# Will this change to a Trainium2 kernel pass its check?

The kernel runs 3 model parts in a row (loftr, citri, dsdec) on the 8 cores of one Trainium2 chip. It is written with Tile and Bass and kept as a source tree under src/, which a build step joins into one file. The check builds it, runs it in the instruction-level simulator with the race detector on, and compares the outputs with a reference. The source before the change passes.

## The change

~~~diff
--- a/src/dsdec/load.py
+++ b/src/dsdec/load.py
@@ -14,8 +14,9 @@
 def early(k):
     return by_heads(k, "w_uk") + whole(k, "w_kv", "dsdec_w_kv") + halves(k, "w_qd", "dsdec_w_q")
 def middle(k):
-    return (by_heads(k, "w_uv") + halves(k, "w_gate", "dsdec_w_gate") + whole(k, "w_od", "dsdec_w_o")
-            + halves(k, "w_upd", "dsdec_w_up"))
+    return by_heads(k, "w_uv") + whole(k, "w_od", "dsdec_w_o")
+def late(k):
+    return halves(k, "w_gate", "dsdec_w_gate") + halves(k, "w_upd", "dsdec_w_up")
 def last(k):
     down, at, out = k.ins["dsdec_w_down"][:, :].rearrange("(r x) n -> x r n", r=8), 0, []
     for m, size in enumerate(PIECES):
--- a/src/schedule.py
+++ b/src/schedule.py
@@ -89,11 +89,11 @@
     gather(k, 3, k["land_m"][:, :, :], k["mixTd"][:, :, :].rearrange("p h t -> p (h t)"))
     y1 = [(k.outs[1][128 * r:128 * r + 256, :], k.rows1[r:r + 2].rearrange("r p f -> (r p) f")) for r in range(0, 8, 2)]
     k.stream.pause("land_m")
-    store(k, *y1[0])
+    k.stream.run("stream_last", dsdec_load.last(k))
     dsdec.out(k)
     gather(k, 4, k["land_x"][:, :, :], k["x2s16"][:, :])
     k.stream.pause("land_x")
-    for pair in y1[1:]:
+    for pair in y1:
         store(k, *pair)
     dsdec.ffn_up(k)
     gather(k, 5, k["land_h"][:, :, :], k["hidTd"][:, :, :].rearrange("p m t -> p (m t)"))
~~~

## Review

The diff removes the load of w_gate and w_upd from middle into a new function late, and adds a run named stream_last and moves the first y1 store in src/schedule.py. This look opens src/schedule.py around the hunk: who runs early, middle, late and last, and in what order with the pauses?

~~~text
$ cat -n src/schedule.py | sed -n '50,125p'
50	    taps.by_pool(k, 2)
51	    gather(k, 0, k["land_state"][:, :, :], k["part"][:, :])
52	    taps.by_pool(k, 3)
53	    k.stream.pause("land_state")
54	    up, down = loftr_load.weights(k, "w_mup", "w_mdown")
55	    lat = dsdec_load.cache(k)
56	    k.stream.run("stream_loftr2", [lat[3], up, down])
57	    k.stream.run("stream_citri", citri_load.weights(k))
58	    loftr.queries(k)
59	    taps.by_pool(k, 1)
60	    dsdec.turn_cache(k, "cache_a", range(0, 6), 9)
61	    loftr.middle(k)
62	    rows_from_first(k, 2, k["x48"][:, :, :].rearrange("p c t -> p (c t)"), k["x48s"][:, :, :].rearrange("p c t -> p (c t)"))
63	    rows_to_first(k, 4, [(lambda r: k.rows0[r], k["y0a"][:, :]), (lambda r: k.tail0[r], k["y0b"][0:32, :])], [k.rows0, k.tail0])
64	    for odd in range(2):
65	        k.nc.scalar.dma_start(out=k["y0p"][64 * odd:64 * odd + 64, :], in_=k["y0a"][odd::2, :])
66	    k.stream.run("stream_query", dsdec_load.early(k) + lat[4:] + citri_load.scale(k))
67	    citri.hidden(k)
68	    gather(k, 1, k["land_hsum"][:, :], k["msg_hsum"][:, :], "R p f -> S (R p) f")
69	    dsdec.fill(k, "hT1", "sqT", "q32", "p32")
70	    rows_from_first(k, 3, k["y48"][:, :, :].rearrange("p c t -> p (c t)"), k["y48s"][:, :, :].rearrange("p c t -> p (c t)"), last=True)
71	    k.stream.pause("y48")
72	    k.stream.run("stream_gate", dsdec_load.middle(k))
73	def last_layer(k):
74	    dsdec.turn_uk(k)
75	    dsdec.query(k)
76	    dsdec.fill(k, "xs", "mixTd", "hidTd")
77	    scatter(k, 0, k["land_q"][:, :, :], k["msg_q"][:, :, :])
78	    scatter(k, 1, k["land_k"][:, :, :], k["kvs"][:, :], "R (S j) f -> S j R f")
79	    dsdec.wait_for_queries(k)
80	    k.stream.pause("land_q")
81	    k.stream.run("stream_late", dsdec_load.last(k))
82	    store(k, k.outs[0][0:1024, :], k.rows0.rearrange("r p f -> (r p) f"))
83	    store(k, k.outs[0][1024:1280, :], k.tail0.rearrange("r p f -> (r p) f"))
84	    dsdec.score(k)
85	    rows_to_first(k, 7, [(lambda r: k.rows1[r, 0::2, :], k["y1"][0:64, :]), (lambda r: k.rows1[r, 1::2, :], k["y1"][64:128, :])], [k.rows1])
86	    dsdec.attend(k)
87	    scatter(k, 2, k["land_c"][:, :, :], k["msg_c"][:, :, :])
88	    dsdec.values(k)
89	    gather(k, 3, k["land_m"][:, :, :], k["mixTd"][:, :, :].rearrange("p h t -> p (h t)"))
90	    y1 = [(k.outs[1][128 * r:128 * r + 256, :], k.rows1[r:r + 2].rearrange("r p f -> (r p) f")) for r in range(0, 8, 2)]
91	    k.stream.pause("land_m")
92	    store(k, *y1[0])
93	    dsdec.out(k)
94	    gather(k, 4, k["land_x"][:, :, :], k["x2s16"][:, :])
95	    k.stream.pause("land_x")
96	    for pair in y1[1:]:
97	        store(k, *pair)
98	    dsdec.ffn_up(k)
99	    gather(k, 5, k["land_h"][:, :, :], k["hidTd"][:, :, :].rearrange("p m t -> p (m t)"))
100	    dsdec.ffn_down(k)
101	    gather(k, 6, k["land_y"][:, :, :], k["ys"][:, :], last=True)
102	    out = k.outs[2][:, :].rearrange("t (r h c) -> h t r c", r=8, h=2)
103	    for half, engine in enumerate((k.nc.sync, k.nc.scalar)):
104	        engine.dma_start(out=out[half], in_=k["land_y"][64 * half:64 * half + 48, :, :])
~~~

The order is: early at line 66, middle at line 72 as stream_gate, last at line 81 as stream_late, and no printed line calls late; the hunk adds a second run of last as stream_last and leaves line 81. This look asks where src names the gate and up weights, the stream names, and any caller of late.

~~~text
$ grep -rnE 'w_gate|w_upd|stream_late|stream_last|stream_gate|\blate\b|w_downd?\b|def pause|PIECES' src
src/citri/pool.py:14:        m = chain(k, parts[:, c, :], [(k[f"w_down{i // 4}"][:, i % 4, 128 * c:128 * c + 128], k["parts"][:, :, i])
src/citri/mlp.py:46:            m = nc.tensor.matmul(out, k["hidc"][:, i, :], k[f"w_down{i // 4}"][:, i % 4, cols], start=False,
src/citri/plan.py:8:    out += [Slot(f"w_down{i}", (128, 4, 1024), BF16, "cdown", 8192 * i, "load", "pool") for i in range(4)]
src/citri/load.py:5:    out += [(f"w_down{i}", k[f"w_down{i}"][:, :, :], down[:, 4 * i:4 * i + 4, :]) for i in range(4)]
src/main.py:13:        "dsdec_w_gate": (None, ALL),
src/main.py:15:        "dsdec_w_down": (None, ALL),
src/schedule.py:72:    k.stream.run("stream_gate", dsdec_load.middle(k))
src/schedule.py:81:    k.stream.run("stream_late", dsdec_load.last(k))
src/common/stream.py:18:    def pause(self, landing):
src/dsdec/config.py:13:PIECES = (128, 128, 96)
src/dsdec/plan.py:9:                                                      ("w_gate", HID, "diag", 0, "up", "ffn_up"),
src/dsdec/plan.py:10:                                                      ("w_upd", HID, "wa", 14592, "conv", "ffn_up")) for i in range(2)]
src/dsdec/plan.py:20:        Slot("w_downd", (128, 8, 3, SLICE), BF16, "cdown", 0, "kept", "ffn_down"),
src/dsdec/run.py:70:    with Section(k, "dsdec_up", pe="ones ident land_x h2Td w_gate0 w_gate1 w_upd0 w_upd1 fold small hidd b2 b3 b4 b5 b6 b7",
src/dsdec/run.py:76:    with Section(k, "dsdec_down", pe="ones land_h w_downd b1 b7", dve="ys x2s b1") as s:
src/dsdec/ffn.py:5:from src.dsdec.config import CHUNKS, EPS, HID, PAD, PART, PIECES, WIDTH
src/dsdec/ffn.py:37:        for n, w in enumerate(("w_gate", "w_upd")):
src/dsdec/ffn.py:49:    for n, size in enumerate(PIECES):
src/dsdec/ffn.py:54:    s.dve(v.tensor_copy(k["hidTd"][0:PIECES[2], 2, :], ps[0:PIECES[2], 2, :]))
src/dsdec/ffn.py:59:        for n, size in enumerate(PIECES):
src/dsdec/ffn.py:62:                                     k["w_downd"][0:size, r, n, PART * half:PART * half + PART], start=r + n == 0,
src/dsdec/cache.py:5:PIECES = [(b, c) for b in range(SEQS) for c in range(0, LATC, 2)] + [(0, LATC), (2, LATC)]
src/dsdec/cache.py:7:    nc, (b, c) = k.nc, PIECES[i]
src/dsdec/cache.py:33:        (b, c), engine = PIECES[i], engines[n % len(engines)]
src/dsdec/load.py:1:from src.dsdec.config import PIECES, ROT, SEQS
src/dsdec/load.py:17:    return (by_heads(k, "w_uv") + halves(k, "w_gate", "dsdec_w_gate") + whole(k, "w_od", "dsdec_w_o")
src/dsdec/load.py:18:            + halves(k, "w_upd", "dsdec_w_up"))
src/dsdec/load.py:20:    down, at, out = k.ins["dsdec_w_down"][:, :].rearrange("(r x) n -> x r n", r=8), 0, []
src/dsdec/load.py:21:    for m, size in enumerate(PIECES):
src/dsdec/load.py:22:        out.append(("w_downd", k["w_downd"][0:size, :, m, :], down[at:at + size]))
~~~

This look asks what halves, whole and last in src/dsdec/load.py, the file of the first hunk, produce and which tiles they fill.

~~~text
$ cat -n src/dsdec/load.py | sed -n '1,40p'
1	from src.dsdec.config import PIECES, ROT, SEQS
2	def halves(k, slot, name):
3	    source = k.ins[name][:, :].rearrange("(h c p) n -> h p c n", h=2, p=128)
4	    return [(f"{slot}{i}", k[f"{slot}{i}"][:, :, :], source[i]) for i in range(2)]
5	def cache(k):
6	    lat = k.ins["dsdec_lat_past"][:, :, :].rearrange("b (p s) c -> b p s c", p=128)
7	    rot = k.ins["dsdec_rot_past"][:, :, :].rearrange("(i t) (p s) c -> t i p s c", t=2, p=128)
8	    pairs = [("rot", k["rot"][:, i, :, ROT * t:ROT * t + ROT], rot[t, i]) for i in range(SEQS // 2) for t in range(2)]
9	    return [(f"lat{b}", k[f"lat{b}"][:, :, :], lat[b]) for b in range(SEQS)] + pairs
10	def by_heads(k, slot):
11	    return [(slot, k[slot][:, :, :, :], k.ins["dsdec_" + slot][:, :, :].rearrange("(c p) h e -> p c h e", p=128))]
12	def whole(k, slot, name):
13	    return [(slot, k[slot][:, :, :], k.ins[name][:, :].rearrange("(c p) n -> p c n", p=128))]
14	def early(k):
15	    return by_heads(k, "w_uk") + whole(k, "w_kv", "dsdec_w_kv") + halves(k, "w_qd", "dsdec_w_q")
16	def middle(k):
17	    return (by_heads(k, "w_uv") + halves(k, "w_gate", "dsdec_w_gate") + whole(k, "w_od", "dsdec_w_o")
18	            + halves(k, "w_upd", "dsdec_w_up"))
19	def last(k):
20	    down, at, out = k.ins["dsdec_w_down"][:, :].rearrange("(r x) n -> x r n", r=8), 0, []
21	    for m, size in enumerate(PIECES):
22	        out.append(("w_downd", k["w_downd"][0:size, :, m, :], down[at:at + size]))
23	        at += size
24	    return out
25	def constants(k):
26	    out = [("turns", k["turns"][:, i, :], k.ins[name][0:1, :].to_broadcast([128, 32]))
27	           for i, name in enumerate(("dsdec_cos", "dsdec_sin"))]
28	    row = k.ins["dsdec_g_c"][:].rearrange("(r c) -> r c", r=1)
29	    return out + [("g_c", k["g_c"][:, :], row.to_broadcast([SEQS, 512]))]
~~~

The grep shows no caller of late in src, and lines 16-18 of src/dsdec/load.py are the lone loader of w_gate and w_upd there; src/dsdec/ffn.py line 37 still names them. src/common/stream.py line 18 defines pause. This look asks what run does with a repeated w_downd.

~~~text
$ cat -n src/common/stream.py | sed -n '1,60p'
1	RING = 4
2	class Stream:
3	    def __init__(self, k):
4	        self.k, self.next = k, 0
5	        self.ring = [k.tc.alloc_semaphore(f"stream_{i}") for i in range(RING)]
6	    def run(self, name, loads):
7	        k, engine = self.k, self.k.nc.sync
8	        done, count = {}, {}
9	        with k.tc.tile_critical(name=name, done=done):
10	            for slot, out, source in loads:
11	                sem = self.ring[self.next % RING]
12	                self.next += 1
13	                if sem.name in count:
14	                    engine.wait_ge(sem, count[sem.name])
15	                engine.dma_start(out=out, in_=source).then_inc(sem, 16)
16	                count[sem.name] = count.get(sem.name, 0) + 16
17	                done.setdefault((sem, count[sem.name]), []).append(k[slot][:])
18	    def pause(self, landing):
19	        sync = self.k.nc.sync
20	        sync.keepalive_nop([sync.lower_ap(self.k[landing][:])])
21	    def group(self, name, engine, loads):
22	        k, done = self.k, {}
23	        sem = k.tc.alloc_semaphore(name)
24	        with k.tc.tile_critical(name=name, done=done):
25	            for _, out, source in loads:
26	                engine.dma_start(out=out, in_=source).then_inc(sem, 16)
27	            done[sem, 16 * len(loads)] = [k[slot][:] for slot in dict.fromkeys(load[0] for load in loads)]
~~~

src/dsdec/plan.py lines 9, 10 and 20 declare the gate, up and down weights as slots, each with a region and an offset. This look asks where Slot and Section are defined in src, and where slot tiles are created, opened or released.

~~~text
$ grep -rnE 'class |def __getitem__|\.tile\(|tile_pool|release|Slot = |def (open|close|take|fill|store|enter)|Section\(k, "dsdec' src
src/schedule.py:34:def store(k, out, landing):
src/common/sync.py:4:class Section:
src/common/arena.py:17:class Slot:
src/common/arena.py:50:class Memory:
src/common/arena.py:60:    def __getitem__(self, name):
src/common/stream.py:2:class Stream:
src/common/exchange.py:6:def open_links(k, landings, exchanges):
src/common/kernel.py:4:class Kernel:
src/common/kernel.py:10:    def __getitem__(self, name):
src/loftr/load.py:11:def fills(k):
src/build.py:43:class Module:
src/build.py:112:            self.edit(n.lineno, line.index(n.name.encode(), line.index(b"class " if isinstance(n, ast.ClassDef) else b"def ", n.col_offset) + 4), n.name, self.prefix + n.name)
src/dsdec/absorb.py:7:def fill(k, s, *names):
src/dsdec/run.py:13:    with Section(k, "dsdec_uk", pe="w_uk ident b6 b7", act="ukT b7", dve="ukT b6") as s:
src/dsdec/run.py:15:def fill(k, *names):
src/dsdec/run.py:19:    with Section(k, "dsdec_query",
src/dsdec/run.py:34:    with Section(k, "dsdec_wait", pe=lists["pe"] + " pick bias2 squeezed w_ex xsel b0 b1 b3",
src/dsdec/run.py:44:    with Section(k, "dsdec_score", pe="ones q32 qd latT rotT new newT rotn rotnT ident b0 b1 b2 b3",
src/dsdec/run.py:57:    with Section(k, "dsdec_context", pe=f"p spread spreadT p32 new ctx ident {LATS} b0 b4 b5 b6",
src/dsdec/run.py:62:    with Section(k, "dsdec_values", pe="ones land_c w_uv b1 b7", dve="mixTd b1") as s:
src/dsdec/run.py:66:    with Section(k, "dsdec_out", pe="ones land_m w_od b2 b7", dve="xs x2s x2s16 b2") as s:
src/dsdec/run.py:70:    with Section(k, "dsdec_up", pe="ones ident land_x h2Td w_gate0 w_gate1 w_upd0 w_upd1 fold small hidd b2 b3 b4 b5 b6 b7",
src/dsdec/run.py:76:    with Section(k, "dsdec_down", pe="ones land_h w_downd b1 b7", dve="ys x2s b1") as s:
~~~

Line 37 of src/dsdec/ffn.py names w_gate and w_upd in a loop. This look asks which instructions read those tiles and what comes before them in that section.

~~~text
$ cat -n src/dsdec/ffn.py | sed -n '20,72p'
20	    squares = factor(k, s)
21	    for half, bank in enumerate(TURN):
22	        ps = k.bank16(bank)[:, 0:512].rearrange("p (c t) -> p c t", t=PAD)
23	        for q in range(4):
24	            m = nc.tensor.transpose(ps[:, 2 * q:2 * q + 2, :].rearrange("p c t -> p (c t)"), k["land_x"][:, 4 * half + q, :],
25	                                    k["ident"][:, :])
26	        wait(v, s.pe(m))
27	        for lo in (0, 4):
28	            c = 8 * half + lo
29	            gain = of(k, "dsdec_g_m", c, 4).unsqueeze(2).to_broadcast([128, 4, PAD])
30	            turned.append(s.dve(v.tensor_tensor(k["h2Td"][:, c:c + 4, :], ps[:, lo:lo + 4, :], gain, ALU.mult)))
31	    out = k.bank(GATED)
32	    for c in range(CHUNKS):
33	        if c % 4 == 0:
34	            wait(nc.tensor, turned[c // 4])
35	        if c == 4:
36	            root = fold(k, s, squares)
37	        for n, w in enumerate(("w_gate", "w_upd")):
38	            m = nc.tensor.matmul(out[PAD * n:PAD * n + PAD, 0:HID], k["h2Td"][:, c, :], k[f"{w}{c // 8}"][:, c % 8, :],
39	                                 start=c == 0, stop=c == CHUNKS - 1, skip_group_check=True)
40	    m = s.pe(m)
41	    wait(nc.scalar, m, root)
42	    low, high = slice(0, PAD), slice(PAD, 2 * PAD)
43	    g = s.act(nc.scalar.activation(k["gated"][high, :], out[low, 0:HID], ACT.Silu, scale=k["small"][low, 3:4]))
44	    wait(v, g)
45	    m = s.dve(v.scalar_tensor_tensor(k["hidd"][:, :], out[high, 0:HID], k["small"][high, 3:4], k["gated"][high, :],
46	                                     ALU.mult, ALU.mult))
47	    ps, at = k.bank16(HIDDEN)[:, 0:3 * PAD].rearrange("p (m t) -> p m t", m=3), 0
48	    wait(nc.tensor, m)
49	    for n, size in enumerate(PIECES):
50	        m = nc.tensor.transpose(ps[0:size, n, :], k["hidd"][:, at:at + size], k["ident"][0:PAD, 0:PAD])
51	        at += size
52	    wait(v, s.pe(m))
53	    s.dve(v.tensor_copy(k["hidTd"][:, 0:2, :], ps[:, 0:2, :]))
54	    s.dve(v.tensor_copy(k["hidTd"][0:PIECES[2], 2, :], ps[0:PIECES[2], 2, :]))
55	def down(k, s):
56	    nc = k.nc
57	    out = k.bank(OUT)[:, 0:PART]
58	    for r in range(8):
59	        for n, size in enumerate(PIECES):
60	            for half in range(2):
61	                m = nc.tensor.matmul(out[PAD * half:PAD * half + PAD, :], k["land_h"][0:size, r, PAD * n:PAD * n + PAD],
62	                                     k["w_downd"][0:size, r, n, PART * half:PART * half + PART], start=r + n == 0,
63	                                     stop=r == 7 and n == 2, skip_group_check=True)
64	    wait(nc.vector, s.pe(m))
65	    s.dve(nc.vector.tensor_tensor(k["ys"][:, :], out, k["x2s"][:, :], ALU.add))
~~~

The grep showed src/dsdec/plan.py line 9 placing w_gate in diag at 0 and line 10 placing w_upd in wa at 14592. This look asks which other decoder slots lie in those regions and until which stage each lives.

~~~text
$ cat -n src/dsdec/plan.py | sed -n '1,60p'
1	from src.common.arena import Slot
2	from src.common.names import BF16, F32
3	from src.dsdec.config import (CHUNKS, HID, KV, LATC, OWN_HEADS, PAD, PART, PARTS, PASTC, QUERY, ROWS, SEQS, SLICE, TOKENS)
4	def weights():
5	    half = CHUNKS // 2
6	    lat = [Slot(f"lat{b}", (128, PASTC, 512), BF16, "latn", 4096 * b, "load", "context") for b in range(SEQS)]
7	    pairs = [Slot(f"{n}{i}", (128, half, cols), BF16, region, at + 2 * half * cols * i, first, last)
8	             for n, cols, region, at, first, last in (("w_qd", OWN_HEADS * QUERY, "wa", 0, "up", "project"),
9	                                                      ("w_gate", HID, "diag", 0, "up", "ffn_up"),
10	                                                      ("w_upd", HID, "wa", 14592, "conv", "ffn_up")) for i in range(2)]
11	    return lat + pairs + [
12	        Slot("rot", (128, SEQS // 2, PASTC, 128), BF16, "latn", 24576, "load", "cache"),
13	        Slot("latT", (128, SEQS, LATC, 512), BF16, "latt", 0, "cache", "scores"),
14	        Slot("rotT", (128, SEQS // 2, 512), BF16, "latt", 24576, "cache", "scores"),
15	        Slot("w_kv", (128, CHUNKS, KV), BF16, "wa", 12288, "conv", "project"),
16	        Slot("w_uk", (128, LATC, OWN_HEADS, 128), BF16, "wa", 30720, "conv", "uk"),
17	        Slot("ukT", (128, OWN_HEADS, 512), BF16, "wa", 30720, "uk_out", "absorb"),
18	        Slot("w_od", (128, CHUNKS, SLICE), BF16, "cup", 11264, "down", "merge"),
19	        Slot("w_uv", (128, LATC, OWN_HEADS, 128), BF16, "wa", 25856, "conv", "mix_d"),
20	        Slot("w_downd", (128, 8, 3, SLICE), BF16, "cdown", 0, "kept", "ffn_down"),
21	        Slot("turns", (128, 2, 32), BF16, "const", 5280, "load", "end"),
22	        Slot("g_c", (SEQS, 512), BF16, "const", 5408, "load", "end"),
23	    ]
24	def slots():
25	    w, c, d = "work", "cup", "cdown"
26	    message = OWN_HEADS * PARTS * SEQS, OWN_HEADS * LATC * SEQS
27	    return weights() + [
28	        Slot("xdT", (128, CHUNKS // 2, TOKENS), BF16, w, 0, "kept", "own_gate"),
29	        Slot("sqT", (128, CHUNKS // 2, PAD), BF16, w, 1024, "kept", "project"),
30	        Slot("xsel", (128, 2, TOKENS), BF16, w, 768, "own_gate", "own_gate"),
31	        Slot("hT1", (128, CHUNKS, PAD), BF16, w, 2048, "kept", "project"),
32	        Slot("kvs", (TOKENS, KV), F32, w, 4096, "absorb", "absorb"),
33	        Slot("land_k", (SEQS, 8, KV), F32, c, 28672, "kept", "fresh"),
34	        Slot("qn", (128, 128), BF16, w, 4384, "absorb", "absorb"),
35	        Slot("qc", (128, 2, 32), F32, w, 4640, "absorb", "absorb"),
36	        Slot("qs", (128, 2, 32), F32, w, 4896, "absorb", "absorb"),
37	        Slot("qr", (128, 2, 32), BF16, w, 5152, "absorb", "absorb"),
38	        Slot("qnT", (128, 2, PAD), BF16, w, 7616, "absorb", "absorb"),
39	        Slot("msg_q", (128, 8, message[0]), BF16, w, 5504, "kept", "absorb"),
40	        Slot("land_q", (128, 8, message[0]), BF16, w, 6496, "kept", "scores"),
41	        Slot("q32", (128, PARTS, SEQS, 32), BF16, w, 25600, "kept", "scores"),
42	        Slot("p32", (128, PASTC, SEQS, 32), BF16, w, 27520, "kept", "context"),
43	        Slot("land_x", (128, 8, PART), BF16, c, 21504, "kept", "ffn_up"),
44	        Slot("land_h", (128, 8, 3 * PAD), BF16, c, 23552, "kept", "ffn_down"),
45	        Slot("land_y", (128, 8, PART), BF16, c, 26624, "kept", "end"),
46	        Slot("land_m", (128, 8, OWN_HEADS * PAD), BF16, c, 1024, "kept", "merge"),
47	        Slot("x2s", (128, PART), F32, d, 14336, "merge", "ffn_down"),
48	        Slot("x2s16", (128, PART), BF16, d, 14848, "merge", "merge"),
49	        Slot("xs", (128, PART), BF16, d, 15104, "own_gate", "merge"),
50	        Slot("h2Td", (128, CHUNKS, PAD), BF16, d, 15360, "ffn_up", "ffn_up"),
51	        Slot("gated", (128, HID), F32, d, 17408, "ffn_up", "ffn_up"),
52	        Slot("hidd", (PAD, HID), BF16, d, 18816, "ffn_up", "ffn_up"),
53	        Slot("hidTd", (128, 3, PAD), BF16, d, 19520, "kept", "ffn_up"),
54	        Slot("ys", (128, PART), BF16, d, 19904, "ffn_down", "end"),
55	        Slot("new", (SEQS, 512), BF16, d, 20160, "fresh", "context"),
56	        Slot("newT", (128, LATC, SEQS), BF16, d, 21184, "fresh", "scores"),
57	        Slot("rotn", (SEQS, 2, 32), BF16, d, 21248, "fresh", "fresh"),
58	        Slot("rotnT", (64, SEQS), BF16, d, 21376, "fresh", "scores"),
59	        Slot("kc", (SEQS, 2, 32), F32, d, 21408, "fresh", "fresh"),
60	        Slot("ks", (SEQS, 2, 32), F32, d, 21664, "fresh", "fresh"),
~~~

src/dsdec/ffn.py lines 37-39 multiply by w_gate and w_upd in every chunk, and src/dsdec/plan.py lines 9-10 put them in diag and wa. After the change no load in src fills them. src/common/arena.py holds Slot and Memory; what does a slot become, and does a release or a first write guard an unfilled one?

~~~text
$ cat -n src/common/arena.py | sed -n '1,75p'
1	from dataclasses import dataclass
2	from concourse import mybir
3	from src.common.names import F32, KB
4	REGIONS = {
5	    "const": 7 * KB + 512,
6	    "work": 32 * KB,
7	    "wa": 32 * KB,
8	    "latn": 27 * KB,
9	    "latt": 30 * KB,
10	    "cup": 32 * KB,
11	    "cdown": 32 * KB,
12	    "gate": 4 * KB,
13	    "diag": 11 * KB,
14	}
15	BANKS = 8
16	@dataclass(frozen=True)
17	class Slot:
18	    name: str
19	    shape: tuple
20	    dtype: object
21	    region: str
22	    at: int
23	    first: str
24	    last: str
25	    @property
26	    def nbytes(self):
27	        n = 4 if self.dtype == F32 else 2
28	        for d in self.shape[1:]:
29	            n *= d
30	        return -(-n // 32) * 32
31	def starts():
32	    out, at = {}, 0
33	    for name, size in REGIONS.items():
34	        out[name] = at
35	        at += size
36	    return out, at
37	def check(slots, order):
38	    base, total = starts()
39	    when = {name: i for i, name in enumerate(order)}
40	    spans = []
41	    for s in slots:
42	        assert s.at % 32 == 0 and s.at + s.nbytes <= REGIONS[s.region], f"{s.name} leaves region {s.region}"
43	        lo = base[s.region] + s.at
44	        spans.append((lo, lo + s.nbytes, when[s.first], when[s.last], s.name))
45	    for i, a in enumerate(spans):
46	        for b in spans[:i]:
47	            clash = a[0] < b[1] and b[0] < a[1] and a[2] <= b[3] and b[2] <= a[3]
48	            assert not clash, f"{a[4]} and {b[4]} share bytes while both are live"
49	    return base, total
50	class Memory:
51	    def __init__(self, nc, slots, order):
52	        base, total = check(slots, order)
53	        low = -(-nc._sbuf_addr_for_side("left") // 32) * 32
54	        nc.alloc_sbuf_tensor("arena", [128, total], mybir.dt.uint8)
55	        self.slots = {s.name: s for s in slots}
56	        assert len(self.slots) == len(slots), "two slots have one name"
57	        self.tensors = {s.name: nc.alloc_sbuf_tensor_at(s.name, list(s.shape), s.dtype, offset=low + base[s.region] + s.at)
58	                        for s in slots}
59	        self.banks = [nc.alloc_psum_tensor(f"bank{i}", [128, 512], F32) for i in range(BANKS)]
60	    def __getitem__(self, name):
61	        return self.tensors[name]
~~~

This look asks, in lib/concourse, how a read of unwritten or overlaid SBUF is reported: at build by Tile or at run by the simulator.

~~~text
$ grep -rnE 'uninit|unwritten|never written|not written|before (it|any|being) (is |was )?writ|no writer|read.before.writ|stale' lib/concourse
(library or docs, not printed)
~~~

src/common/arena.py lines 54-58 make slots plain SBUF tensors at fixed offsets, so nothing there opens an unfilled slot; the grep found check_uninitialized_reads in lib/concourse/timeline_sim.py line 176. How does that check treat bytes last written under another tensor's name?

~~~text
$ grep -rnE 'check_uninitialized_reads|uninitialized|ninitialised|another tensor|other tensor|last_writer|owner.*(sbuf|tensor)|tensor.*reused' lib/concourse
(library or docs, not printed)
~~~

The slots lie at fixed places: w_gate in diag from 0 and w_upd in wa from 14592, by src/dsdec/plan.py lines 9-10. Which other slots in src lie in those two regions, at what offsets and until which stage?

~~~text
$ grep -rnE '"diag"|"wa"' src
src/citri/plan.py:12:        Slot("diag_a", (128, 2, TAPS, 256), BF16, "wa", 0, "taps", "conv"),
src/citri/plan.py:13:        Slot("diag_b", (128, 2, TAPS, 256), BF16, "diag", 0, "taps", "conv"),
src/common/arena.py:7:    "wa": 32 * KB,
src/common/arena.py:13:    "diag": 11 * KB,
src/loftr/plan.py:43:        Slot("w_q", (128, 4, 512), BF16, "wa", 0, "load", "query"),
src/loftr/plan.py:44:        Slot("w_k", (128, 4, 512), BF16, "wa", 4096, "load", "keys"),
src/loftr/plan.py:45:        Slot("w_v", (128, 4, 512), BF16, "wa", 8192, "load", "keys"),
src/loftr/plan.py:46:        Slot("w_o", (128, 4, 512), BF16, "wa", 12288, "load", "attn_out"),
src/loftr/plan.py:47:        Slot("w_mup", (128, 4, 1024), BF16, "wa", 16384, "load", "mlp"),
src/loftr/plan.py:48:        Slot("w_mdown", (128, 8, 512), BF16, "wa", 24576, "load", "mlp"),
src/dsdec/plan.py:8:             for n, cols, region, at, first, last in (("w_qd", OWN_HEADS * QUERY, "wa", 0, "up", "project"),
src/dsdec/plan.py:9:                                                      ("w_gate", HID, "diag", 0, "up", "ffn_up"),
src/dsdec/plan.py:10:                                                      ("w_upd", HID, "wa", 14592, "conv", "ffn_up")) for i in range(2)]
src/dsdec/plan.py:15:        Slot("w_kv", (128, CHUNKS, KV), BF16, "wa", 12288, "conv", "project"),
src/dsdec/plan.py:16:        Slot("w_uk", (128, LATC, OWN_HEADS, 128), BF16, "wa", 30720, "conv", "uk"),
src/dsdec/plan.py:17:        Slot("ukT", (128, OWN_HEADS, 512), BF16, "wa", 30720, "uk_out", "absorb"),
src/dsdec/plan.py:19:        Slot("w_uv", (128, LATC, OWN_HEADS, 128), BF16, "wa", 25856, "conv", "mix_d"),
~~~

src/citri/plan.py lines 12-13 put diag_a at wa 0 and diag_b at diag 0, both ending at conv, and bass_interp_rust.pyi line 462 says that, with the check at its default of True, reads of unwritten or another tensor's bytes raise. How does lib/concourse/tile.py treat the done counts of a tile_critical, and a second critical on one ring?

~~~text
$ grep -rnE '\bdone\b|never written|no writer|without a write' lib/concourse/tile.py
(library or docs, not printed)
~~~

The grep in lib/concourse/tile.py did not show how done counts or a second critical on one ring are handled, so that stays open. The gate tiles: the grep over src found middle at src/dsdec/load.py lines 17-18 as the lone load of w_gate and w_upd, and no caller of late. Does the check stop on ffn.py line 38 reading tiles without a load?

## Verdict

1. The change takes w_gate and w_upd out of middle into late, delays the first y1 store behind land_x, and adds stream_last, which runs last. Line 81 of src/schedule.py stays: stream_late also runs last. Nothing in the printed src or the diff calls late.
2. Before, stream_gate (line 72) loaded both weights through src/dsdec/load.py lines 17-18. Now no load fills them, while src/dsdec/ffn.py lines 37-39 still multiply by them.
3. src/common/arena.py lines 54-58 give slots plain tensors at fixed offsets, so no slot opening there catches the missing load. w_gate starts at diag 0, as diag_b does (src/citri/plan.py line 13, taps to conv). w_upd starts at wa 14592, inside loftr's w_o; loftr's w_mup starts at wa 16384 (src/loftr/plan.py lines 46-47).
4. bass_interp_rust.pyi line 462 says that with the default check unwritten bytes, or another tensor's, raise. The first matmul, with w_gate0, thus likely stops the run.
5. w_downd is loaded twice with the same data; stream.py line 17 declares it in done both times. How Tile orders the two writes and reuses the four ring semaphores was not read, so a refusal or semaphore race remains open, weighed lower. The order of the diag_b writes against the late read was not read either; a data race stays open, weighed lower.
6. The missing load weighs most: bad read.

Forecast: bad read.

## The check

~~~text
tile_stack_loftr_citri_dsdec.py: 48 modules, 1696 lines
E   concourse.bass_interp.WorkerFailure: Worker process crashed during simulation: 1 (exit code 1), 3 (exit code 1), 5 (exit code 1), 7 (exit code 1), 8 (exit code 1)
E   Worker 1 raised RuntimeError: Attempt to read data for sbuf tensor timed_kernel/w_gate0_200 (id: 113) accessed memory that's potentially conflicting with
E     - timed_kernel/diag_b_164 (debug: Some(OpDebugInfo(OpDebugInfoData { op_name: None, tensorizer_id: None, filename: Some("tile_stack_loftr_citri_dsdec.py"), lineno: Some(71), bass_funcname: Some("common_arena__Memory.__init__"), kernel_name: Some("test_tile_stack_loftr_citri_dsdec:timed_kernel"), 
E    [len(self.mem_ids) = 170]
E   caused by RuntimeError: in instruction I-6436: OpDebugInfo(OpDebugInfoData { op_name: None, tensorizer_id: None, filename: Some("tile_stack_loftr_citri_dsdec.py"), lineno: Some(899), bass_funcname: Some("dsdec_ffn__up"), kernel_name: Some("test_tile_stack_loftr_citri_dsdec:timed_kernel"), 
E   (The other workers' errors are in this exception's `raised`, and on stderr.)
1 failed
~~~

## Finding the cause

The check stops on the gate read: w_gate0 found bytes of diag_b in dsdec_ffn up, as the printed message says. A refusal at the build is ruled out, as the workers crashed during simulation; the message says nothing of a semaphore race. This look asks which lines of the changed src now load w_gate, w_upd and w_downd, and whether late has a caller.

~~~text
$ grep -rnE 'dsdec_load\.|stream\.(run|pause)|def (early|middle|late|last|store)|halves\(' src
src/schedule.py:30:    k.stream.run("stream_loftr", loftr_load.weights(k, "w_k", "w_v", "w_q", "w_o") + dsdec_load.cache(k)[0:3])
src/schedule.py:32:    k.stream.group("tables", nc.sync, consts.rest(k, table) + dsdec_load.constants(k))
src/schedule.py:34:def store(k, out, landing):
src/schedule.py:53:    k.stream.pause("land_state")
src/schedule.py:55:    lat = dsdec_load.cache(k)
src/schedule.py:56:    k.stream.run("stream_loftr2", [lat[3], up, down])
src/schedule.py:57:    k.stream.run("stream_citri", citri_load.weights(k))
src/schedule.py:66:    k.stream.run("stream_query", dsdec_load.early(k) + lat[4:] + citri_load.scale(k))
src/schedule.py:71:    k.stream.pause("y48")
src/schedule.py:72:    k.stream.run("stream_gate", dsdec_load.middle(k))
src/schedule.py:73:def last_layer(k):
src/schedule.py:80:    k.stream.pause("land_q")
src/schedule.py:81:    k.stream.run("stream_late", dsdec_load.last(k))
src/schedule.py:91:    k.stream.pause("land_m")
src/schedule.py:92:    k.stream.run("stream_last", dsdec_load.last(k))
src/schedule.py:95:    k.stream.pause("land_x")
src/common/sync.py:19:    def early(self, mark, names):
src/loftr/run.py:28:def middle(k):
src/dsdec/load.py:2:def halves(k, slot, name):
src/dsdec/load.py:14:def early(k):
src/dsdec/load.py:15:    return by_heads(k, "w_uk") + whole(k, "w_kv", "dsdec_w_kv") + halves(k, "w_qd", "dsdec_w_q")
src/dsdec/load.py:16:def middle(k):
src/dsdec/load.py:18:def late(k):
src/dsdec/load.py:19:    return halves(k, "w_gate", "dsdec_w_gate") + halves(k, "w_upd", "dsdec_w_up")
src/dsdec/load.py:20:def last(k):
~~~

The printed src/schedule.py lines define store at 34, which the change calls later in last_layer. This look asks on which engine the y1 stores run.

~~~text
$ cat -n src/schedule.py | sed -n '1,49p'
1	from src.citri import load as citri_load
2	from src.citri import plan as citri_plan
3	from src.citri import run as citri
4	from src.citri import taps
5	from src.common import consts, vectors
6	from src.common.exchange import gather, open_links, rows_from_first, rows_to_first, scatter
7	from src.common.names import BF16
8	from src.common.stream import Stream
9	from src.dsdec import load as dsdec_load
10	from src.dsdec import plan as dsdec_plan
11	from src.dsdec import run as dsdec
12	from src.loftr import load as loftr_load
13	from src.loftr import plan as loftr_plan
14	from src.loftr import run as loftr
15	ORDER = ["load", "norm_in", "keys", "cache", "query", "taps", "state", "mix", "attn_out", "mlp", "handover", "conv", "uk", "uk_out",
16	         "up", "down", "pool", "kept", "project", "absorb", "own_gate", "fresh", "scores", "context", "citri_out", "y1_out", "mix_d", "merge",
17	         "ffn_up", "ffn_down", "end"]
18	def slots():
19	    return consts.slots() + vectors.slots() + loftr_plan.slots() + citri_plan.slots() + dsdec_plan.slots()
20	def loads(k):
21	    nc, table = k.nc, consts.tables(k.nc)
22	    consts.load_cast(k, table)
23	    k.rank = nc.partition_id()
24	    own, side = loftr_load.rows(k)
25	    k.stream.group("rows_own", nc.sync, own)
26	    k.stream.group("rows_side", nc.sync, side)
27	    k.stream.group("vectors_early", nc.scalar, vectors.rows(k, "vec_rows", vectors.EARLY))
28	    k.stream.group("taps", nc.scalar, vectors.taps(k))
29	    k.stream.group("bias_early", nc.scalar, vectors.bias_rows(k, range(4)))
30	    k.stream.run("stream_loftr", loftr_load.weights(k, "w_k", "w_v", "w_q", "w_o") + dsdec_load.cache(k)[0:3])
31	    k.stream.group("vectors_late", nc.sync, vectors.rows(k, "vec_rows2", vectors.LATE) + vectors.bias_rows(k, range(4, 8)))
32	    k.stream.group("tables", nc.sync, consts.rest(k, table) + dsdec_load.constants(k))
33	    loftr_load.fills(k)
34	def store(k, out, landing):
35	    k.nc.sync.dma_start(out=out, in_=landing, cond=k.rank < 1)
36	def run(k):
37	    with k.tc.manual_schedule():
38	        k.stream = Stream(k)
39	        k.rows0, k.tail0, k.rows1 = (k.nc.dram_tensor(name, [8, rows, cols], BF16)[:, :, :] for name, rows, cols in (
40	            ("y0_rows", 128, 512), ("y0_tail", 32, 512), ("y1_rows", 128, 1024)))
41	        landings = [k[n][:] for n in ("land_state", "land_hsum", "x48", "y48")] + [k.rows0, k.tail0]
42	        with open_links(k, landings, 5) as k.links:
43	            first_layers(k)
44	        landings = [k[n][:] for n in ("land_q", "land_k", "land_c", "land_m", "land_x", "land_h", "land_y")]
45	        with open_links(k, landings + [k.rows1], 8) as k.links:
46	            last_layer(k)
47	def first_layers(k):
48	    loads(k)
49	    loftr.front(k)
~~~

The check printed the error of worker 1 and lists workers 3, 5, 7 and 8 as crashed too. This look asks what check.log says of the other workers: the same read of w_gate0, or another cause.

~~~text
$ cat -n check.log | sed -n '1,60p'
1	INFO:   [cond-exclusive-waw] 6 predicated DRAM writes, 0 Sync edges downgraded to NoSync
2	INFO:   [tile-sched] seeded slot tags at schedule_block entry: 0
3	INFO: coresim phase load the stock activation tables: 1.13s wall, 0.56s cpu in this process
4	INFO: coresim shared blob: 0.03GiB/core x 8 cores = 0.27GiB (poisoned at alloc) less 0.13GiB of inputs used in place; top mems: citri_w_up0=0.00GiB, citri_w_down0=0.00GiB, dsdec_lat_past=0.00GiB, y1_rows=0.00GiB, out_1=0.00GiB, dsdec_w_q=0.00GiB, dsdec_w_up=0.00GiB, dsdec_w_gate=0.00GiB; the run needs 0.2GiB (extra 0.0GiB), 0.2GiB fits
5	INFO: coresim phase allocate and poison shared mems (76 mems): 0.07s wall, 0.41s cpu in this process
6	INFO: forking 8 workers one after another
7	Worker: 1, cores: [0]
8	Worker: 2, cores: [1]
9	Worker: 3, cores: [2]
10	Worker: 4, cores: [3]
11	Worker: 5, cores: [4]
12	Worker: 6, cores: [5]
13	Worker: 7, cores: [6]
14	Worker: 8, cores: [7]
15	INFO: coresim phase fork 8 workers: 0.33s wall, 0.31s cpu in this process
16	INFO: coresim phase copy 0.1 GB of inputs into 8 cores (0.1 GB used in place): 0.02s wall, 0.05s cpu in this process
17	Worker 8 failed:
18	RuntimeError: in instruction I-6436: OpDebugInfo(OpDebugInfoData { op_name: None, tensorizer_id: None, filename: Some("tile_stack_loftr_citri_dsdec.py"), lineno: Some(899), bass_funcname: Some("dsdec_ffn__up"), kernel_name: Some("test_tile_stack_loftr_citri_dsdec:timed_kernel"), ant_traceback: Some("  File \"test_sim_stack_loftr_citri_dsdec.py\", line 1161, in test_tile_stack_loftr_citri_dsdec\n    _rtest()\n  File \"test_sim_stack_loftr_citri_dsdec.py\", line 867, in test_tile_stack_loftr_citri_dsdec\n    _ret = tile_stack_loftr_citri_dsdec_kernel(tc, ins, outs)\n  File \"src/main.py:18, in tile_stack_loftr_citri_dsdec_kernel\n    schedule__run(common_kernel__Kernel(tc, ins, outs, schedule__slots(), schedule__ORDER))\n  File \"src/schedule.py:46, in schedule__run\n    schedule__la
34	RuntimeError: Attempt to read data for sbuf tensor timed_kernel/w_gate0_200 (id: 113) accessed memory that's potentially conflicting with
37	Worker 1 failed:
[cut]
~~~

The grep shows no call of late in src, and last called at lines 81 and 92 of src/schedule.py. check.log shows worker 8 stopped in the same instruction I-6436, with the same message on w_gate0, and lists worker 1 after it. Does giving stream_late the late list at line 81 cure the read, with w_downd loaded once by stream_last?

The message says that instruction I-6436 in dsdec_ffn up reads w_gate0 where the bytes are possibly those of diag_b. Both slots start at diag 0 (src/dsdec/plan.py line 9, src/citri/plan.py line 13). The change took w_gate and w_upd out of middle in src/dsdec/load.py and put them in late (lines 18-19), but line 81 of src/schedule.py still gives stream_late the list last, and no line in src calls late. So the weights are not loaded, diag_b's bytes stay, and the matmul of src/dsdec/ffn.py line 38 reads them. The change also added line 92, a second run of last, so w_downd is loaded twice. The cure is to run late at line 81.

~~~diff
--- a/src/schedule.py
+++ b/src/schedule.py
@@ -78,7 +78,7 @@
     scatter(k, 1, k["land_k"][:, :, :], k["kvs"][:, :], "R (S j) f -> S j R f")
     dsdec.wait_for_queries(k)
     k.stream.pause("land_q")
-    k.stream.run("stream_late", dsdec_load.last(k))
+    k.stream.run("stream_late", dsdec_load.late(k))
     store(k, k.outs[0][0:1024, :], k.rows0.rearrange("r p f -> (r p) f"))
     store(k, k.outs[0][1024:1280, :], k.tail0.rearrange("r p f -> (r p) f"))
     dsdec.score(k)
~~~

The check likely passes: the four halves of w_gate and w_upd are loaded after the land_q pause, before dsdec.ffn_up, and w_downd comes once, after the land_m pause. The order of the ring semaphores between the runs was not read, so a semaphore race is the lesser risk.

~~~text
tile_stack_loftr_citri_dsdec.py: 48 modules, 1696 lines
Relative error of output 0 in the simulator: 2.714e-03
Relative error of output 1 in the simulator: 3.326e-03
Relative error of output 2 in the simulator: 4.614e-03
1 passed
~~~

## Why

The change moved the loads of w_gate and w_upd from middle to late in src/dsdec/load.py, but nothing in src called late: line 81 of src/schedule.py still ran last as stream_late, and line 92 ran it again as stream_last. So no load filled w_gate0, the matmul in src/dsdec/ffn.py line 38 read it at diag 0, where diag_b also starts, and the check stopped in dsdec_ffn up, naming w_gate0 and diag_b. With late called at line 81 the check passed. That edit also ended the double load of w_downd, so the runs do not isolate whether the double load alone would fail. In these versions, the kernel held where a stream run ahead of dsdec.ffn_up loaded w_gate and w_upd, and failed where none did.

Read before the verdict: src/schedule.py:50-125, src/dsdec/load.py:1-40, src/common/stream.py:1-60, src/dsdec/ffn.py:20-72, src/dsdec/plan.py:1-60, src/common/arena.py:1-75.
